# Will this change to a Trainium2 kernel pass its check?

The kernel runs 4 model parts in a row (aimv2, gmlpb, mamba370, rnnt) on the 8 cores of one Trainium2 chip. It is written with Tile and Bass and kept as a source tree under src/, which a build step joins into one file. The check builds it, runs it in the instruction-level simulator with the race detector on, and compares the outputs with a reference. The source before the change passes.

## The change

~~~diff
--- a/src/aimv2/dense.py
+++ b/src/aimv2/dense.py
@@ -8,7 +8,7 @@
 from src.gmlpb.loads import constants
 from src.gmlpb.position import Turn, pad
 from src.mamba370 import weights
-ISSUE = {0: "rin1", 1: "down01", 2: "win1", 4: "win2", 5: "win0"}
+ISSUE = {1: "down01", 2: "win1", 4: "win2", 5: "win0"}
 def dense(k):
     nc = k.nc
     with section(k, "aimv2_dense"):
--- a/src/common/outputs.py
+++ b/src/common/outputs.py
@@ -27,7 +27,7 @@
         return gather(k, ("y1_all", 768, 512, _tokens(k["y1"], ABC)), ("y0_all", 768, 1024, _tokens(k["y0_0"], ABC)))
 def store_early(k, y1, y0):
     mark = k.nc.dram_tensor("mark", [1, 16], BF16)
-    with k.tc.issue_after(k.nc.sync.dma_start(out=mark[:, :], in_=k["recv5_1"][0:1, 0, 0:16]).ins):
+    with k.tc.issue_after(k.nc.sync.dma_start(out=mark[:, :], in_=k["recv5_1"][0:1, 0, 0, 0:16]).ins):
         store(k, k.outs[1], y1[:])
         store(k, k.outs[0][0:768, :], y0[:])
 def late(k):
--- a/src/common/vectors.py
+++ b/src/common/vectors.py
@@ -2,8 +2,8 @@
 from src.common.arena import CONST
 from src.common.dims import BF16, F32, SEQ
 from src.common.pe import flip, flip_out
-FIRST = {"gmlpb_g_a0": 0, "gmlpb_b_a0": 4, "mamba370_g_a": 8, "mamba370_g_o": 16, "taps": 32, "rnnt_g_m": 48, "rnnt_b_m": 52, "rnnt_b_mup": 56, "rnnt_b_in": 72, "rnnt_b_o": 84}
-ROWS = 88
+FIRST = {"gmlpb_g_a0": 0, "gmlpb_b_a0": 4, "mamba370_g_a": 8, "mamba370_g_o": 16, "taps": 18, "rnnt_g_m": 34, "rnnt_b_m": 38, "rnnt_b_mup": 42, "rnnt_b_in": 58, "rnnt_b_o": 70}
+ROWS = 74
 PLAN = {
     "rows": (CONST + 3488, [ROWS, 128], BF16),
     "cols": (CONST + 1280, [128, ROWS], F32),
--- a/src/gmlpb/dense_out.py
+++ b/src/gmlpb/dense_out.py
@@ -17,7 +17,7 @@
                     dve.hold(nc.tensor, dve(nc.vector.tensor_tensor(prod[:, 8 * q + core:8 * q + core + 4], k[f"recv3_{q}"][:, half], gate[:, q, half], ALU.mult)))
                     if q == core == 0:
                         dve.hold(nc.sync)
-                        k.stream.issue("rin0")
+                        k.stream.issue("down12")
                 u = 2 * core + q
                 nc.tensor.matmul(k.bank[5][0:ABC, :], prod[:, 8 * q + core, :], k[f"wout{u // 8}"][:, u % 8, :], start=u == 0, stop=False)
         row = slice(96, 97)
--- a/src/main.py
+++ b/src/main.py
@@ -18,6 +18,8 @@
         "mamba370_dt_bias": (EIGHT,),
         "mamba370_a_log": (EIGHT,),
         "mamba370_skip": (EIGHT,),
+        "mamba370_g_o": (EIGHT,),
+        "mamba370_w_o": (EIGHT, None),
         "rnnt_h0": (EIGHT, None),
     }
 def tile_stack_aimv2_gmlpb_mamba370_rnnt_kernel(tc, ins, outs):
--- a/src/mamba370/loads.py
+++ b/src/mamba370/loads.py
@@ -6,8 +6,8 @@
 def _pg(k):
     return [((ALL, ALL, slice(0, 256)), k.ins["mamba370_w_u"][:, 2048:2304].rearrange("(k p) n -> p k n", p=128)),
             ((ALL, ALL, slice(256, 260)), k.ins["mamba370_w_dt"].rearrange("(k p) n -> p k n", p=128))]
-def _out(n, h):
-    return lambda k: [(ALL, k.ins["mamba370_w_o"][1024 * h:1024 * h + 1024, 512 * n:512 * n + 512].rearrange("(k p) n -> p k n", p=128))]
+def _out(k):
+    return [(ALL, k.ins["mamba370_w_o"].rearrange("(f p) n -> p f n", p=128))]
 W_IN = [("wzv", [128, 2, 8, 256], _zv), ("wpg", [128, 8, 260], _pg), ("wf", [128, 4, 772], None)]
-W_OUT = [[(f"mwo{n}{h}", [128, 8, 512], _out(n, h)) for h in range(2)] for n in range(2)]
+W_OUT = [("mwo", [128, 2, 1024], _out)]
 
--- a/src/mamba370/mix.py
+++ b/src/mamba370/mix.py
@@ -45,9 +45,9 @@
         s.mark(f"R{h}", k.pe, last)
     def finish(self, f):
         k, s = self.k, self.s
-        send = k[f"send5_{f}"][:].rearrange("p c l -> p (c l)")
+        gated = k[f"gated{f}"][:].rearrange("p c l -> p (c l)")
         s.need(k.nc.vector, f"R{2 * f}", f"R{2 * f + 1}", f"Uz{f}")
-        for out, mix, gate in zip(cores(send), time(self.acc[f][:]), cores(k["zs"][:, f, :])):
+        for out, mix, gate in zip(cores(gated), time(self.acc[f][:]), cores(k["zs"][:, f, :])):
             last = k.nc.vector.tensor_tensor(out, mix, gate, ALU.mult)
         s.mark(f"F{f}", k.dve, last)
 
--- a/src/mamba370/own.py
+++ b/src/mamba370/own.py
@@ -1,8 +1,7 @@
-from src.common.dims import AB, ACT, ALU, BF16
+from src.common.dims import AB, ALU, BF16, CORES
 from src.common.pe import flip, flip_out, mm
 from src.common.norms import rstd
 from src.common.section import finished
-from src.common.vectors import column
 from src.mamba370.config import INNER
 def norm_in(k, ready, bank):
     nc, dve, act, y, st = k.nc, k.dve, k.act, k["y1"], k["mstats"]
@@ -13,78 +12,36 @@
     dve.hold(nc.tensor, c)
     view, c = flip(k, bank, k["hn"][:], AB, 4)
     return flip_out(k, k["send4"][:], view, c)
-def gains_out(k):
-    nc, g = k.nc, column(k, "mamba370_g_o", 16).rearrange("p (c f) -> p f c", f=2)
-    gained, squared = [], []
-    for f in range(2):
-        m = k[f"recv5_{f}"]
-        gained.append(k.dve(nc.vector.tensor_tensor(k["mg"][:, f], m[:], g[:, f].unsqueeze(2).to_broadcast([128, 8, AB]), ALU.mult)))
-        squared.append(k.act(nc.scalar.activation(k["sq"][:, f], m[:], ACT.Square)))
-    return gained, squared
 def turned(k, ready, bank):
     k.dve.hold(k.nc.tensor, ready)
     view, c = flip(k, bank, k["y1"][0:AB, :], AB, 4)
     k.pe.hold(k.nc.scalar, c)
     return k.act(k.nc.scalar.copy(k["y1T"][:], view))
-def sums(k, squared, bank):
-    nc, pe = k.nc, k.pe
-    k.act.hold(nc.tensor, squared)
-    for q in range(16):
-        last = nc.tensor.matmul(bank[:, 0:AB], k["ones"][:], k["sq"][:, q // 8, q % 8, :], start=q == 0, stop=q == 15)
-    c = pe(last)
-    finished(k, "sq", (k.act, squared), (pe, c))
-    return rstd(k, k["mrs"][:], bank[:, 0:AB], [(pe, c)], 1 / INNER)
-def _pair(bank):
-    return bank[:, 0:2 * AB].rearrange("p (t a) -> p t a", t=2)
-def w_out(k, gained, banks):
-    nc, pe = k.nc, k.pe
-    for f in range(2):
-        for t in range(4):
-            k.dve.hold(nc.tensor, gained[f])
-            k.stream.ready(nc.tensor, "mwo00", "mwo01")
-            for c in range(8):
-                tile = 2 * c + f
-                w = k[f"mwo0{tile // 8}"][:, tile % 8, 128 * t:128 * t + 128]
-                last = mm(k, _pair(banks[t // 2])[:, t % 2], w, k["mg"][:, f, c, :], f == t % 2 == c == 0, f == 1 and c == 7)
-            if f:
-                pe(last)
-            yield
-    for h in range(2):
-        k.stream.release(f"mwo0{h}", pe, pe.n)
-def rest_sums(k, bank):
-    k.stream.ready(k.nc.tensor, "mwo10", "mwo11")
-    for q in range(16):
-        tile = 2 * (q % 8) + q // 8
-        last = mm(k, bank[0:AB, :], k["mg"][:, q // 8, q % 8, :], k[f"mwo1{tile // 8}"][:, tile % 8, :], q == 0, q == 15)
-        if q == 15:
-            k.pe(last)
-            for h in range(2):
-                k.stream.release(f"mwo1{h}", k.pe, k.pe.n)
-        yield
-def rest_out(k, bank, count):
-    nc, dve, col = k.nc, k.dve, k["mcol"][0:AB, :]
-    dve(nc.vector.scalar_tensor_tensor(k["mdiag"][0:AB, :], k["mrs"][0:AB, :], 1.0, k["ident"][0:AB, 0:AB], ALU.mult, ALU.mult, accum_out=col))
+def scale(k, bank):
+    for c in range(CORES):
+        last = mm(k, bank[:, 0:AB], k["ones"][:], k["recv5_1"][:, c, 2, :], c == 0, c == CORES - 1)
+    return rstd(k, k["mrs"][:], bank[:, 0:AB], [(k.pe, k.pe(last))], 1 / INNER)
+def add_up(k, piece, bank):
+    out = _tiles(bank)[:, 2 * (piece % 2):2 * (piece % 2) + 2]
+    for c in range(CORES):
+        last = mm(k, out, k["ident"][:], k[f"recv5_{piece}"][:, c, 0:2, :], piece % 2 == c == 0, c == CORES - 1)
+    return k.pe(last)
+def _tiles(bank):
+    return bank[:, 0:4 * AB].rearrange("p (t a) -> p t a", t=4)
+def add(k, scale, bank, count, name):
+    nc, dve, part = k.nc, k.dve, k["mpart"]
+    k.act.hold(nc.vector, scale)
     k.pe.hold(nc.vector, count)
+    dve(nc.vector.tensor_tensor(part[:], _tiles(bank), k["mrs"][:].unsqueeze(1).to_broadcast([128, 4, AB]), ALU.mult))
     dve.hold(nc.vector)
-    finished(k, "y2", (dve, dve(nc.vector.scalar_tensor_tensor(k["y2"][:, 512:1024], bank[0:AB, :], col, k["y1"][0:AB, :], ALU.mult, ALU.add))))
-def add(k, scale, banks, count):
-    nc, dve, done = k.nc, k.dve, []
-    rs = k["mrs"][:].unsqueeze(1).to_broadcast([128, 2, AB])
-    k.act.hold(nc.vector, scale)
-    for h in range(2):
-        part, tiles = k["mpart"][:, 2 * h:2 * h + 2], slice(2 * h, 2 * h + 2)
-        k.pe.hold(nc.vector, count - 2 + 2 * h)
-        dve(nc.vector.tensor_tensor(part, _pair(banks[h]), rs, ALU.mult))
-        dve.hold(nc.vector)
-        done.append(dve(nc.vector.tensor_tensor(k["y2T0"][:, tiles], part, k["y1T"][:, tiles], ALU.add)))
-    return done
-def rows(k, ready, bank):
+    return dve(nc.vector.tensor_tensor(k[name][:], part[:], k["y1T"][:], ALU.add))
+def rows(k, ready, bank, name):
     k.dve.hold(k.nc.tensor, ready)
     ps = bank[:].bitcast(BF16)
     for t in range(4):
-        last = k.nc.tensor.transpose(ps[0:AB, 128 * t:128 * t + 128], k["y2T0"][:, t, :], k["ident"][:])
+        last = k.nc.tensor.transpose(ps[0:AB, 128 * t:128 * t + 128], k[name][:, t, :], k["ident"][:])
     return k.pe(last)
-def rows_out(k, count, bank):
+def rows_out(k, count, bank, half):
     k.pe.hold(k.nc.vector, count)
-    finished(k, "y2", (k.dve, k.dve(k.nc.vector.tensor_copy(k["y2"][:, 0:512], bank[:].bitcast(BF16)[0:AB, 0:512]))))
+    finished(k, "y2", (k.dve, k.dve(k.nc.vector.tensor_copy(k["y2"][:, 512 * half:512 * half + 512], bank[:].bitcast(BF16)[0:AB, 0:512]))))
 
--- /dev/null
+++ b/src/mamba370/partial.py
@@ -0,0 +1,35 @@
+from src.common.dims import ACT, ALU
+from src.common.vectors import column
+PIECES = ((0, 1), (2, 3), (4, 5), (6, 7))
+BANKS = ((1, "Uz1"), (2, "Uz0"), (5, "X2"), (7, "vd"), (3, "F0"), (6, "X3"), (4, "F1"), (1, "O0"))
+class Partial:
+    def __init__(self, k, s):
+        self.k, self.s = k, s
+    def gain(self):
+        k, nc = self.k, self.k.nc
+        k.stream.ready(nc.vector, "mwo")
+        for f in range(2):
+            last = nc.vector.tensor_scalar(k["mwo"][:, f], k["mwo"][:, f], column(k, "mamba370_g_o", 2)[:, f:f + 1], None, ALU.mult)
+        self.s.mark("wo", k.dve, last)
+    def product(self, t, *features):
+        k, s, nc = self.k, self.s, self.k.nc
+        number, reader = BANKS[t]
+        s.need(nc.tensor, "wo", reader)
+        for f in features:
+            s.need(nc.tensor, f"F{f}")
+            last = nc.tensor.matmul(k.bank[number][:], k["mwo"][:, f, 128 * t:128 * t + 128], k[f"gated{f}"][:].rearrange("p c l -> p (c l)"), start=f == 0, stop=f == 1)
+        s.mark(f"Y{t}", k.pe, last)
+    def out(self, t, engine, lane):
+        k, s = self.k, self.s
+        s.need(engine, f"Y{t}")
+        copy = engine.copy if engine is k.nc.scalar else engine.tensor_copy
+        s.mark(f"O{t}", lane, copy(k[f"send5_{t // 2}"][:, :, t % 2, :], k.bank[BANKS[t][0]][:].rearrange("p (c l) -> p c l", c=8)))
+    def square(self, f):
+        k, s = self.k, self.s
+        s.need(k.nc.scalar, f"F{f}", "L3")
+        s.mark(f"Q{f}", k.act, k.nc.scalar.activation(k[f"msq{f}"][:], k[f"gated{f}"][:], ACT.Square))
+    def squares(self):
+        k, s = self.k, self.s
+        s.need(k.nc.vector, "Q0", "Q1")
+        s.mark("Q", k.dve, k.nc.vector.tensor_tensor(k["send5_1"][:, :, 2, :], k["msq0"][:], k["msq1"][:], ALU.add))
+
--- a/src/mamba370/plan.py
+++ b/src/mamba370/plan.py
@@ -32,18 +32,23 @@
     "th1": (W + 1024, [128, T], BF16),
     "th2": (W + 2048, [128, T], BF16),
     "th3": (W + 3072, [128, T], BF16),
-    "send5_0": (EXTRA + 6144, [128, CORES, AB], BF16),
-    "send5_1": (EXTRA + 7168, [128, CORES, AB], BF16),
-    "recv5_0": (RECV + 12800, [128, CORES, AB], BF16),
-    "recv5_1": (RECV + 13824, [128, CORES, AB], BF16),
-    "mg": (W + 24576, [128, 2, CORES, AB], BF16),
-    "sq": (W + 26624, [128, 2, CORES, AB], BF16),
+    "gated0": (EXTRA + 6144, [128, CORES, AB], BF16),
+    "gated1": (EXTRA + 7168, [128, CORES, AB], BF16),
+    "msq0": (W + 30720, [128, CORES, AB], BF16),
+    "msq1": (W + 31744, [128, CORES, AB], BF16),
+    "send5_0": (W + 24576, [128, CORES, 2, AB], BF16),
+    "send5_1": (W + 26624, [128, CORES, 3, AB], BF16),
+    "send5_2": (W, [128, CORES, 2, AB], BF16),
+    "send5_3": (W + 2048, [128, CORES, 2, AB], BF16),
+    "recv5_0": (RECV, [128, CORES, 2, AB], BF16),
+    "recv5_1": (RECV + 2048, [128, CORES, 3, AB], BF16),
+    "recv5_2": (RECV + 5120, [128, CORES, 2, AB], BF16),
+    "recv5_3": (RECV + 12800, [128, CORES, 2, AB], BF16),
     "y2": (W + 22528, [AB, DIM], BF16),
     "y1T": (W + 19712, [128, 4, AB], BF16),
-    "mrs": (W + 28672, [128, AB], F32),
-    "mpart": (W + 28928, [128, 4, AB], F32),
-    "y2T0": (W + 29952, [128, 4, AB], BF16),
-    "mcol": (W + 30464, [128, 1], F32),
-    "mdiag": (W + 30528, [128, AB], F32),
+    "mrs": (W + 6144, [128, AB], F32),
+    "mpart": (W + 6400, [128, 4, AB], F32),
+    "y2T0": (W + 7424, [128, 4, AB], BF16),
+    "y2T1": (W + 8192, [128, 4, AB], BF16),
 }
 
--- a/src/mamba370/sequence.py
+++ b/src/mamba370/sequence.py
@@ -4,6 +4,7 @@
 from src.common.section import behind, finished, section
 from src.mamba370 import link, steps
 from src.mamba370.mix import Mix
+from src.mamba370.partial import PIECES, Partial
 from src.mamba370.project import Project, in_order
 from src.rnnt.loads import biases
 EXP = "exp_and_others"
@@ -12,10 +13,10 @@
     act, dve = (nc.scalar, k.act), (nc.vector, k.dve)
     with section(k, "mamba_sequence"):
         s = Steps(k)
-        p, mix = Project(k, s), Mix(k, s, bank[5:7])
+        p, mix, part = Project(k, s), Mix(k, s, bank[5:7]), Partial(k, s)
         in_order(k, s)
         s.need(nc.sync, "in4")
-        k.stream.issue("mwo11")
+        k.stream.issue("rup0")
         rows = biases(k, k.io[0])
         p.dense("3", bank[1])
         steps.sizes(k, s, bank[7])
@@ -34,6 +35,7 @@
         p.evac("1", *act)
         p.conv("2", bank[3])
         steps.rows_out(k, s, bank[7])
+        part.gain()
         p.conv("3", bank[4])
         p.tanh("2")
         mix.spread(0)
@@ -83,15 +85,30 @@
         mix.product(2)
         p.silu("z0")
         mix.finish(0)
+        part.square(0)
+        for t in range(4):
+            part.product(t, 0)
         mix.join(3)
         mix.product(3)
         mix.finish(1)
+        part.square(1)
+        for t in range(4):
+            part.product(t, 1)
+        part.out(0, *dve)
+        part.out(1, *act)
+        part.squares()
+        part.out(2, *dve)
+        part.out(3, *act)
+        for t in range(4, 8):
+            part.product(t, 0, 1)
+            part.out(t, *(act if t % 2 else dve))
         finished(k, "pre", s.at["C0"])
         finished(k, "bmd", (k.io[0], rows))
-        finished(k, "send5_0", s.at["F0"])
-        finished(k, "send5_1", s.at["F1"])
+        for i, tiles in enumerate(PIECES):
+            finished(k, f"send5_{i}", *[s.at[f"O{t}"] for t in tiles], *([s.at["Q"]] if i == 1 else []))
+        k.stream.release("mwo", *s.at["Y7"])
         behind(k)
-        s.need(nc.tensor, "behind")
+        s.need(nc.tensor, "behind", "O3")
         Feed(rest_sums(k, bank[0], 10, 22)).drain()
         release(k, 1, 2)
         warm(k, k.bank[7], 1)
--- a/src/rnnt/drive.py
+++ b/src/rnnt/drive.py
@@ -13,14 +13,13 @@
 def drive(k, ready):
     nc, pe, xT = k.nc, k.pe, k["y2T0"]
     k.stream.ready(nc.tensor, "rin0", "rin1")
+    k.dve.hold(nc.tensor, ready)
     done = {}
     for name, gate, bank in GATES:
         out = sums(k, bank)
-        for h in range(2):
-            k.dve.hold(nc.tensor, ready[h])
-            for t in range(4):
-                for kt in range(2):
-                    last = mm(k, out[:, t], k[f"rin{h}"][:, kt, gate, 128 * t:128 * t + 128], xT[:, 2 * h + kt, 0:A], False, h == kt == 1)
+        for t in range(4):
+            for kt in range(4):
+                last = mm(k, out[:, t], k[f"rin{kt // 2}"][:, kt % 2, gate, 128 * t:128 * t + 128], xT[:, kt, 0:A], False, kt == 3)
         done[name] = pe(last)
     for h in range(2):
         k.stream.release(f"rin{h}", pe, pe.n)
--- a/src/rnnt/last.py
+++ b/src/rnnt/last.py
@@ -1,10 +1,10 @@
 from src.aimv2.down import rest_out
 from src.common.dims import LN_EXP, SIGMOID
-from src.common.pe import Feed, warm
+from src.common.pe import warm
 from src.common.section import behind, finished, section
 from src.mamba370 import own
 from src.rnnt import drive, loop, mlp
-LOADS = {0: "rup0", 2: "rup1", 4: "rdn0", 6: "rdn1"}
+LOADS = {0: "rup1", 2: "rdn0", 4: "rdn1"}
 def last(k):
     nc = k.nc
     with section(k, "last"):
@@ -13,39 +13,34 @@
         state = loop.first(k, k.bank[5])
         drive.biases(k, state)
         first_n = loop.early(k, state)
-        gained, squared = own.gains_out(k)
-        k.dve.hold(nc.gpsimd, gained[1])
         padded = k.pool(nc.gpsimd.memset(k["trC"][:], 0.0))
-        first = Feed(own.w_out(k, gained, (k.bank[2], k.bank[7])))
-        first.take(4)
-        scale = own.sums(k, squared[1], k.bank[3])
+        own.add_up(k, 0, k.bank[2])
+        scale = own.scale(k, k.bank[3])
+        summed = own.add_up(k, 1, k.bank[2])
         nc.scalar.preload_act_table_set(SIGMOID)
-        first.drain()
-        ready = own.add(k, scale, (k.bank[2], k.bank[7]), k.pe.n)
+        ready = own.add(k, scale, k.bank[2], summed, "y2T0")
         driven = drive.drive(k, ready)
         k.pool.hold(nc.vector, padded)
-        rest = Feed(own.rest_sums(k, k.bank[3]))
         at = {}
         def between(i):
-            if i == 0:
-                at["rows0"] = own.rows(k, ready[1], k.bank[2])
             if i in LOADS:
                 k.pe.hold(nc.sync)
                 k.stream.issue(LOADS[i])
-            rest.take(2)
-            if i == 7:
-                at["sums"] = k.pe.n
+            if i in (0, 4):
+                at["rows"] = own.rows(k, at.get("second", ready), k.bank[2], f"y2T{i // 4}")
+            if i in (1, 2):
+                at["sums"] = own.add_up(k, i + 1, k.bank[3])
             if i == 8:
                 mlp.early(k, k.dve.n)
             if i == 9:
                 warm(k, k.bank[3], 2)
         def after(i):
-            if i == 0:
-                own.rows_out(k, at["rows0"], k.bank[2])
+            if i in (0, 4):
+                own.rows_out(k, at["rows"], k.bank[2], i // 4)
             if i == 1:
                 rest_out(k, k.bank[0], None, "y0_1")
-            if i == 7:
-                own.rest_out(k, k.bank[3], at["sums"])
+            if i == 2:
+                at["second"] = own.add(k, scale, k.bank[3], at["sums"], "y2T1")
         end = loop.loop(k, driven, first_n, between, after)
         nc.scalar.preload_act_table_set(LN_EXP)
         end = mlp.mlp(k, end)
--- a/src/schedule.py
+++ b/src/schedule.py
@@ -11,19 +11,18 @@
 from src.rnnt.last import last
 from src.rnnt import loads as rnnt_loads
 LOADS = [*gmlpb_loads.POSITION, *aimv2_loads.FIRST[:11], mamba_loads.W_IN[0], *aimv2_loads.FIRST[11:], *mamba_loads.W_IN[1:],
-         rnnt_loads.GATES[1], *aimv2_loads.DOWN[0], *gmlpb_loads.W_IN, *gmlpb_loads.W_OUT, *aimv2_loads.DOWN[1],
-         rnnt_loads.GATES[0], *rnnt_loads.GATES[2:], *mamba_loads.W_OUT[0], *mamba_loads.W_OUT[1], *rnnt_loads.DENSE]
+         *aimv2_loads.DOWN[0], *gmlpb_loads.W_IN, *gmlpb_loads.W_OUT, *aimv2_loads.DOWN[1],
+         *mamba_loads.W_OUT, *rnnt_loads.GATES[2:], *rnnt_loads.GATES[:2], *rnnt_loads.DENSE]
 SLOT = [*range(13),
         0, 13, 1,
         2, 3,
-        14,
         4, 5, 6,
         7, 0, 2,
         8, 9,
         10, 11, 12,
-        7, 2, 8,
-        13, 1, 9, 4,
-        5, 6, 10, 11, 12]
+        13,
+        2, 8, 7, 14,
+        1, 9, 4, 5, 6]
 def run(k):
     attention(k)
     turn = "R e S t -> S e R t"
@@ -37,7 +36,7 @@
     arrived = k.nc.gpsimd.tensor_copy(k["ghalf"][0:1, 0:1], k["recv4"][0:1, 0, 0, 0:1])
     early = outputs.gather_early(k, arrived)
     sequence(k)
-    exchange.send(k, *[(k[f"recv5_{f}"][:], k[f"send5_{f}"][:], "R p S l -> S p R l") for f in range(2)])
+    exchange.send(k, *[(k[f"recv5_{i}"][:], k[f"send5_{i}"][:], "R p S q l -> S p R q l") for i in range(4)])
     outputs.store_early(k, *early)
     last(k)
     outputs.late(k)
~~~

## Review

The change moves mamba370's output projection ahead of the exchange and reshuffles weight slots. How is the order of loads and slots laid out in src/schedule.py?

~~~text
$ cat -n src/schedule.py | sed -n '1,43p'
1	from src.aimv2 import loads as aimv2_loads
2	from src.aimv2.attention import attention
3	from src.aimv2.dense import dense
4	from src.common import exchange, outputs
5	from src.common.dims import ABC
6	from src.gmlpb import loads as gmlpb_loads
7	from src.gmlpb.dense_out import dense_out
8	from src.gmlpb.spatial import spatial
9	from src.mamba370 import loads as mamba_loads
10	from src.mamba370.sequence import sequence
11	from src.rnnt.last import last
12	from src.rnnt import loads as rnnt_loads
13	LOADS = [*gmlpb_loads.POSITION, *aimv2_loads.FIRST[:11], mamba_loads.W_IN[0], *aimv2_loads.FIRST[11:], *mamba_loads.W_IN[1:],
14	         rnnt_loads.GATES[1], *aimv2_loads.DOWN[0], *gmlpb_loads.W_IN, *gmlpb_loads.W_OUT, *aimv2_loads.DOWN[1],
15	         rnnt_loads.GATES[0], *rnnt_loads.GATES[2:], *mamba_loads.W_OUT[0], *mamba_loads.W_OUT[1], *rnnt_loads.DENSE]
16	SLOT = [*range(13),
17	        0, 13, 1,
18	        2, 3,
19	        14,
20	        4, 5, 6,
21	        7, 0, 2,
22	        8, 9,
23	        10, 11, 12,
24	        7, 2, 8,
25	        13, 1, 9, 4,
26	        5, 6, 10, 11, 12]
27	def run(k):
28	    attention(k)
29	    turn = "R e S t -> S e R t"
30	    exchange.send(k, (k["recv1a"][:], k["send1a"][:], turn), (k["recv1b"][:], k["send1b"][:], turn))
31	    dense(k)
32	    exchange.send(k, (k["recv2"][0:ABC], k["gvn"][:].rearrange("p (s f) -> p s f", s=8), "R t S f -> S t R f"))
33	    spatial(k)
34	    exchange.send(k, *[(k[f"recv3_{q}"][:], k[f"send3_{q}"][:], "R f S t -> S f R t") for q in range(2)])
35	    dense_out(k)
36	    exchange.send(k, (k["recv4"][:], k["send4"][:], "R p q l -> S p R q l"))
37	    arrived = k.nc.gpsimd.tensor_copy(k["ghalf"][0:1, 0:1], k["recv4"][0:1, 0, 0, 0:1])
38	    early = outputs.gather_early(k, arrived)
39	    sequence(k)
40	    exchange.send(k, *[(k[f"recv5_{f}"][:], k[f"send5_{f}"][:], "R p S l -> S p R l") for f in range(2)])
41	    outputs.store_early(k, *early)
42	    last(k)
43	    outputs.late(k)
~~~

The schedule lines call sequence(k) before the send of recv5. In which order does src/mamba370/sequence.py run its steps, and which banks does it use?

~~~text
$ cat -n src/mamba370/sequence.py | sed -n '1,80p'
1	from src.aimv2.down import release, rest_sums
2	from src.common.lanes import Steps
3	from src.common.pe import Feed, warm
4	from src.common.section import behind, finished, section
5	from src.mamba370 import link, steps
6	from src.mamba370.mix import Mix
7	from src.mamba370.project import Project, in_order
8	from src.rnnt.loads import biases
9	EXP = "exp_and_others"
10	def sequence(k):
11	    nc, bank = k.nc, k.bank
12	    act, dve = (nc.scalar, k.act), (nc.vector, k.dve)
13	    with section(k, "mamba_sequence"):
14	        s = Steps(k)
15	        p, mix = Project(k, s), Mix(k, s, bank[5:7])
16	        in_order(k, s)
17	        s.need(nc.sync, "in4")
18	        k.stream.issue("mwo11")
19	        rows = biases(k, k.io[0])
20	        p.dense("3", bank[1])
21	        steps.sizes(k, s, bank[7])
22	        p.evac("3", *dve)
23	        p.dense("2", bank[2])
24	        steps.logs(k, s, bank[7])
25	        nc.scalar.preload_act_table_set(EXP)
26	        p.dense("0", bank[0])
27	        p.evac("2", *dve)
28	        steps.softplus(k, s)
29	        steps.run(k, s, bank[7])
30	        p.dense("1", bank[1], "E3")
31	        p.evac("0", *act)
32	        steps.parts(k, s, bank[7])
33	        steps.rows(k, s, bank[7])
34	        p.evac("1", *act)
35	        p.conv("2", bank[3])
36	        steps.rows_out(k, s, bank[7])
37	        p.conv("3", bank[4])
38	        p.tanh("2")
39	        mix.spread(0)
40	        p.silu("2")
41	        mix.spread(1)
42	        p.tanh("3")
43	        mix.cut(0)
44	        p.conv("1", bank[3], "U2")
45	        p.silu("3")
46	        mix.near(0)
47	        mix.cut(1)
48	        p.conv("0", bank[4], "U3")
49	        p.tanh("1")
50	        mix.near(1)
51	        link.links(k, s, [bank[2], bank[0], bank[7]])
52	        p.silu("1")
53	        p.tanh("0")
54	        p.dense("z1", bank[1], "E1")
55	        link.diagonal(k, s)
56	        mix.far(0)
57	        p.silu("0")
58	        link.behind(k, s)
59	        mix.acc = bank[3:5]
60	        mix.spread(2)
61	        mix.skip(0, "U1")
62	        link.turn_values(k, s, bank[7], "behind")
63	        mix.far(1)
64	        mix.cut(2)
65	        mix.join(0)
66	        mix.spread(3)
67	        mix.skip(1, "U0")
68	        p.dense("z0", bank[2], "behind")
69	        k.stream.release("wf", k.pe, k.pe.n)
70	        p.tanh("z1")
71	        link.values(k, s, bank[7])
72	        mix.near(2)
73	        mix.product(0)
74	        mix.cut(3)
75	        mix.join(1)
76	        mix.far(2)
77	        mix.product(1)
78	        p.silu("z1")
79	        p.tanh("z0")
80	        mix.near(3)
~~~

The diff moves tiles in src/mamba370/plan.py. Which byte ranges do the mamba370 tiles hold before the change?

~~~text
$ cat -n src/mamba370/plan.py | sed -n '1,48p'
1	from src.common.arena import CONST, EXTRA, RECV
2	from src.common.arena import WORK as W
3	from src.common.dims import AB, BF16, CORES, F32
4	from src.mamba370.config import DIM, T
5	PLAN = {
6	    "dtap": (W + 41728, [128, 16, 128], BF16),
7	    "dskip": (W + 45824, [128, 2, 128], BF16),
8	    "hn": (W + 16896, [AB, 512], BF16),
9	    "mjunk": (W + 17920, [AB, 512], BF16),
10	    "send4": (W + 18944, [128, 4, AB], BF16),
11	    "mstats": (W + 64896, [128, 8], F32),
12	    "recv4": (RECV + 8704, [128, CORES, 4, AB], BF16),
13	    "mhT": (W + 20448, [128, 4, T], BF16),
14	    "pre": (W + 24544, [128, 4, 516], BF16),
15	    "u": (W + 28672, [128, 4, T], BF16),
16	    "zs": (W + 9728, [128, 2, T], BF16),
17	    **{n: (CONST + 2688 + 64 * i, [128, 4, 4], F32) for i, n in enumerate(("xb", "ab", "da", "runp"))},
18	    "parts": (CONST + 3744, [128, 4, 12], BF16),
19	    "runt": (CONST + 3840, [128, 4, 4], F32),
20	    "run3": (W + 47872, [12, T], BF16),
21	    "runc": (W + 51968, [128, 4, 4], F32),
22	    "dtc": (W + 52032, [128, 4, 4], F32),
23	    "vd": (W + 52096, [128, 4, 4, 64], BF16),
24	    "gt": (W + 54144, [128, 1280], BF16),
25	    "fd0": (W + 56704, [128, 1280], BF16),
26	    "fd1": (W + 16896, [128, 1280], BF16),
27	    "lt0": (W + 59264, [128, 1280], BF16),
28	    "lt1": (W + 61824, [128, 1280], BF16),
29	    "dg0": (W + 6144, [128, 4, 128], F32),
30	    "dg1": (W + 49920, [128, 4, 128], F32),
31	    "th0": (W, [128, T], BF16),
32	    "th1": (W + 1024, [128, T], BF16),
33	    "th2": (W + 2048, [128, T], BF16),
34	    "th3": (W + 3072, [128, T], BF16),
35	    "send5_0": (EXTRA + 6144, [128, CORES, AB], BF16),
36	    "send5_1": (EXTRA + 7168, [128, CORES, AB], BF16),
37	    "recv5_0": (RECV + 12800, [128, CORES, AB], BF16),
38	    "recv5_1": (RECV + 13824, [128, CORES, AB], BF16),
39	    "mg": (W + 24576, [128, 2, CORES, AB], BF16),
40	    "sq": (W + 26624, [128, 2, CORES, AB], BF16),
41	    "y2": (W + 22528, [AB, DIM], BF16),
42	    "y1T": (W + 19712, [128, 4, AB], BF16),
43	    "mrs": (W + 28672, [128, AB], F32),
44	    "mpart": (W + 28928, [128, 4, AB], F32),
45	    "y2T0": (W + 29952, [128, 4, AB], BF16),
46	    "mcol": (W + 30464, [128, 1], F32),
47	    "mdiag": (W + 30528, [128, AB], F32),
48	}
~~~

The plan lines import their bases from src/common/arena.py. Which bases do W, EXTRA, RECV and CONST name?

~~~text
$ cat -n src/common/arena.py | sed -n '1,19p'
1	from concourse import mybir
2	from src.common.dims import BF16, F32
3	KB = 1024
4	TOTAL = 206 * KB
5	CONST = 0
6	RECV = 6 * KB
7	WORK = 22 * KB
8	RING = 86 * KB
9	SLOT = 8 * KB
10	SLOTS = 14
11	EXTRA = RING + SLOT * SLOTS
12	class Arena:
13	    def __init__(self, nc):
14	        self.nc = nc
15	        self.slab = nc.alloc_sbuf_tensor("arena", [128, TOTAL], mybir.dt.uint8)
16	        self.base = 16512
17	        self.bank = [nc.alloc_psum_tensor(f"bank{b}", [128, 512], F32) for b in range(8)]
18	    def place(self, name, offset, shape, dtype=BF16):
19	        return self.nc.alloc_sbuf_tensor_at(name, list(shape), dtype, offset=self.base + offset)
~~~

RING + 8192 * 14 is EXTRA, and the plan puts send5_0 at EXTRA+6144. Hazards so far: reuse of slots 14 and 7, bytes of the new W and RECV tiles, bank readers. The sequence lines call in_order(k, s) and several dense and conv steps. What does src/mamba370/project.py mark and need?

~~~text
$ cat -n src/mamba370/project.py | sed -n '1,48p'
1	from src.common.dims import A, AB, ACT, ALU, CORES, STEPS
2	from src.mamba370.config import VAL, Z
3	def cores(t):
4	    t = t.rearrange("p (c l) -> p c l", c=CORES)
5	    return t[:, :, 0:A].rearrange("p c (i j) -> p c i j", i=STEPS), t[:, :, A:AB]
6	def time(t):
7	    return t[:, 0:480].rearrange("p (i c j) -> p c i j", i=STEPS, c=CORES), t[:, 480:512].rearrange("p (c j) -> p c j", c=CORES)
8	def in_order(k, s):
9	    nc, recv, hT = k.nc, k["recv4"], k["mhT"]
10	    for t, (engine, lane) in enumerate(((nc.vector, k.dve), (nc.scalar, k.act), (nc.vector, k.dve), (nc.scalar, k.act))):
11	        copy = engine.copy if engine is nc.scalar else engine.tensor_copy
12	        s.mark(f"in{t}", lane, copy(hT[:, t, 0:480].rearrange("p (i c j) -> p i c j", i=STEPS, c=CORES), recv[:, :, t, 0:A].rearrange("p c (i j) -> p i c j", i=STEPS)))
13	    s.mark("in4", k.dve, nc.vector.tensor_copy(hT[:, :, 480:512].rearrange("p k (c j) -> p k c j", c=CORES), recv[:, :, :, A:AB].rearrange("p c k j -> p k c j")))
14	class Project:
15	    def __init__(self, k, s):
16	        self.k, self.s, self.bank, self.slot = k, s, {}, {}
17	    def dense(self, f, bank, *after):
18	        k, s = self.k, self.s
19	        lo = Z + 128 * int(f[1]) if f[0] == "z" else VAL + 128 * int(f)
20	        s.need(k.nc.tensor, *after)
21	        for kt in range(4):
22	            last = k.nc.tensor.matmul(bank[:].rearrange("p (c l) -> p c l", c=CORES), k["wf"][:, kt, lo:lo + 128], k["recv4"][:, :, kt, :], start=kt == 0, stop=kt == 3)
23	        self.bank[f] = bank
24	        s.mark("P" + f, k.pe, last)
25	    def evac(self, f, engine, lane):
26	        k, s = self.k, self.s
27	        s.need(engine, "P" + f)
28	        copy = engine.copy if engine is k.nc.scalar else engine.tensor_copy
29	        for out, src in zip(time(k["pre"][:, int(f), 4:516]), cores(self.bank[f][:])):
30	            last = copy(out, src)
31	        s.mark("E" + f, lane, last)
32	    def conv(self, f, bank, *after):
33	        k, s, n = self.k, self.s, int(f)
34	        s.need(k.nc.tensor, "E" + f, *after)
35	        for j in range(4):
36	            last = k.nc.tensor.matmul(bank[:], k["dtap"][:, 4 * n + j, :], k["pre"][:, n, 1 + j:513 + j], start=j == 0, stop=j == 3)
37	        self.bank[f] = bank
38	        s.mark("C" + f, k.pe, last)
39	    def tanh(self, f):
40	        k, s, used = self.k, self.s, list(self.slot)
41	        n = self.slot[f] = len(used) % 4
42	        s.need(k.nc.scalar, ("P" if f[0] == "z" else "C") + f, *(["U" + used[-4]] if len(used) > 3 else []))
43	        s.mark("T" + f, k.act, k.nc.scalar.activation(k[f"th{n}"][:], self.bank[f][:], ACT.Tanh))
44	    def silu(self, f):
45	        k, s, n = self.k, self.s, self.slot[f]
46	        out = k["zs"][:, int(f[1]), :] if f[0] == "z" else k["u"][:, int(f), :]
47	        s.need(k.nc.vector, "T" + f)
48	        s.mark("U" + f, k.dve, k.nc.vector.scalar_tensor_tensor(out, k[f"th{n}"][:], 1.0, self.bank[f][:], ALU.add, ALU.mult))
~~~

The printed sequence lines end at line 80. What follows there at lines 81 to 97?

~~~text
$ cat -n src/mamba370/sequence.py | sed -n '80,97p'
80	        mix.near(3)
81	        mix.join(2)
82	        mix.far(3)
83	        mix.product(2)
84	        p.silu("z0")
85	        mix.finish(0)
86	        mix.join(3)
87	        mix.product(3)
88	        mix.finish(1)
89	        finished(k, "pre", s.at["C0"])
90	        finished(k, "bmd", (k.io[0], rows))
91	        finished(k, "send5_0", s.at["F0"])
92	        finished(k, "send5_1", s.at["F1"])
93	        behind(k)
94	        s.need(nc.tensor, "behind")
95	        Feed(rest_sums(k, bank[0], 10, 22)).drain()
96	        release(k, 1, 2)
97	        warm(k, k.bank[7], 1)
~~~

The diff changes finish in src/mamba370/mix.py. Which marks and banks do spread, far, near, skip, join and product use?

~~~text
$ cat -n src/mamba370/mix.py | sed -n '1,52p'
1	from src.common.dims import ACT, ALU
2	from src.mamba370.config import BEHIND, BLOCKS, HEAD
3	from src.mamba370.project import cores, time
4	class Mix:
5	    def __init__(self, k, s, banks):
6	        self.k, self.s, self.banks, self.acc = k, s, banks, None
7	    def spread(self, h):
8	        k, s = self.k, self.s
9	        s.need(k.nc.tensor, "rows", *([f"X{h - 2}"] if h > 1 else []))
10	        s.mark(f"S{h}", k.pe, k.nc.tensor.matmul(self.banks[h % 2][:], k["heads"][:, h:h + 1].to_broadcast([12, 128]), k["run3"][:], start=True, stop=True))
11	    def cut(self, h):
12	        k, s = self.k, self.s
13	        s.need(k.nc.vector, f"S{h}", "columns", *([f"D{h - 2}"] if h > 1 else []))
14	        bank = self.banks[h % 2][:].rearrange("p (a t) -> p a t", a=4)
15	        s.mark(f"M{h}", k.dve, k.nc.vector.tensor_tensor(k[f"dg{h % 2}"][:], bank, k["runt"][:, :, h].unsqueeze(2).to_broadcast([128, 4, 128]), ALU.min))
16	    def near(self, h):
17	        k, s, rc = self.k, self.s, self.k["runc"]
18	        s.need(k.nc.scalar, f"M{h}", "columns", *([f"J{h - 2}"] if h > 1 else []))
19	        for a in range(4):
20	            last = k.nc.scalar.activation(k[f"fd{h % 2}"][:, 128 * a:128 * a + 128], k[f"dg{h % 2}"][:, a, :], ACT.Exp, bias=rc[:, a, h:h + 1])
21	        s.mark(f"D{h}", k.act, last)
22	    def far(self, h):
23	        k, s, rc = self.k, self.s, self.k["runc"]
24	        s.need(k.nc.scalar, f"M{h}")
25	        for a, (lo, cols) in enumerate(BEHIND):
26	            last = k.nc.scalar.activation(k[f"fd{h % 2}"][:, BLOCKS + lo:BLOCKS + lo + cols], self.banks[h % 2][:, 128 * a + 128:512], ACT.Exp, bias=rc[:, a, h:h + 1])
27	        s.mark(f"X{h}", k.act, last)
28	    def join(self, h):
29	        k, s = self.k, self.s
30	        s.need(k.nc.vector, f"X{h}", "diagonal", "behind", *([f"R{h - 2}"] if h > 1 else []))
31	        s.mark(f"J{h}", k.dve, k.nc.vector.tensor_tensor(k[f"lt{h % 2}"][:], k[f"fd{h % 2}"][:], k["gt"][:], ALU.mult))
32	    def skip(self, f, *after):
33	        k, s = self.k, self.s
34	        s.need(k.nc.tensor, f"U{f}", *after)
35	        s.mark(f"K{f}", k.pe, k.nc.tensor.matmul(self.acc[f][:], k["dskip"][:, f, :], k["u"][:, f, :], start=True, stop=False, skip_group_check=True))
36	    def product(self, h):
37	        k, s, nc, i = self.k, self.s, self.k.nc, h % 2
38	        out = self.acc[h // 2][HEAD * i:HEAD * i + HEAD, :]
39	        s.need(nc.tensor, f"J{h}", "vd")
40	        for a in range(4):
41	            last = nc.tensor.matmul(out[:, 128 * a:128 * a + 128], k["vd"][:, a, h, :], k[f"lt{i}"][:, 128 * a:128 * a + 128], start=False, stop=a == 3, skip_group_check=True)
42	            if a < 3:
43	                lo, cols = BEHIND[a]
44	                last = nc.tensor.matmul(out[:, 128 * a + 128:512], k["vd"][:, a, h, :], k[f"lt{i}"][:, BLOCKS + lo:BLOCKS + lo + cols], start=False, stop=False, skip_group_check=True)
45	        s.mark(f"R{h}", k.pe, last)
46	    def finish(self, f):
47	        k, s = self.k, self.s
48	        send = k[f"send5_{f}"][:].rearrange("p c l -> p (c l)")
49	        s.need(k.nc.vector, f"R{2 * f}", f"R{2 * f + 1}", f"Uz{f}")
50	        for out, mix, gate in zip(cores(send), time(self.acc[f][:]), cores(k["zs"][:, f, :])):
51	            last = k.nc.vector.tensor_tensor(out, mix, gate, ALU.mult)
52	        s.mark(f"F{f}", k.dve, last)
~~~

The BANKS table of the change names the reader X2, X3 and vd. Which lines of src/mamba370/link.py write and mark vd?

~~~text
$ cat -n src/mamba370/link.py | sed -n '1,33p'
1	from src.common.dims import ALU, BF16
2	from src.mamba370.config import BEHIND, BLOCKS, T
3	def links(k, s, banks):
4	    nc = k.nc
5	    s.places = ((banks[0], 0), (banks[1], 0), (banks[2], 0), (banks[1], 384))
6	    s.need(nc.tensor, "U2", "U3")
7	    for a, (bank, at) in enumerate(s.places):
8	        t0 = 128 * a
9	        s.mark(f"L{a}", k.pe, nc.tensor.matmul(bank[:, at:at + T - t0], k["u"][:, 2, t0:t0 + 128], k["u"][:, 3, t0:T], start=True, stop=True))
10	def diagonal(k, s):
11	    s.need(k.nc.vector, "L3")
12	    for a, (bank, at) in enumerate(s.places):
13	        last = k.nc.vector.tensor_tensor(k["gt"][:, 128 * a:128 * a + 128], bank[:, at:at + 128], k["causal"][:], ALU.mult)
14	    s.mark("diagonal", k.dve, last)
15	def behind(k, s):
16	    s.need(k.nc.scalar, "diagonal")
17	    for a in range(3):
18	        bank, at = s.places[a]
19	        lo, n = BEHIND[a]
20	        last = k.nc.scalar.copy(k["gt"][:, BLOCKS + lo:BLOCKS + lo + n], bank[:, at + 128:at + 128 + n])
21	    s.mark("behind", k.act, last)
22	def turn_values(k, s, bank, *after):
23	    nc, ps = k.nc, bank[:].bitcast(BF16)
24	    s.need(nc.tensor, "U0", "U1", *after)
25	    for r in range(4):
26	        for f in range(2):
27	            last = nc.tensor.transpose(ps[:, 256 * r + 128 * f:256 * r + 128 * f + 128], k["u"][:, f, 128 * r:128 * r + 128], k["ident"][:])
28	    s.mark("V", k.pe, last)
29	def values(k, s, bank):
30	    nc = k.nc
31	    s.need(nc.vector, "V", "dtc")
32	    dt = k["dtc"][:].rearrange("p r h -> p (r h)").unsqueeze(2).to_broadcast([128, 16, 64])
33	    s.mark("vd", k.dve, nc.vector.tensor_tensor(k["vd"][:].rearrange("p r h e -> p (r h) e"), bank[:].bitcast(BF16).rearrange("p (g e) -> p g e", e=64), dt, ALU.mult))
~~~

The link lines order gt on L3, and the printed marks Uz1, Uz0, X2, vd, F0, X3 and F1 each come from a step that precedes the product call that names it in BANKS. Slot reuse is open. Which loads, in what shapes, does src/aimv2/loads.py name?

~~~text
$ grep -rnE . src/aimv2/loads.py
1:import concourse.bass as bass
2:from src.common.dims import A, AB, ABC, B, C, D
3:ALL = slice(None)
4:def _cols(name, lo, n, k0=0, k1=1024):
5:    return lambda k: [(ALL, k.ins[name][k0:k1, lo:lo + n].rearrange("(k p) n -> p k n", p=128))]
6:def _two(lo, n):
7:    return lambda k: [((ALL, i), k.ins[f"aimv2_w_{m}"][:, lo:lo + n].rearrange("(k p) n -> p k n", p=128)) for i, m in enumerate(("gate", "up"))]
8:def _down(n, j, cnt):
9:    return lambda k: [((ALL, slice(0, cnt)), k.ins["aimv2_w_down"][1024 * j:1024 * j + 128 * cnt, 512 * n:512 * n + 512].rearrange("(k p) n -> p k n", p=128))]
10:FIRST = [(f"wo{j}", [128, 4, 1024], _cols("aimv2_w_o", 0, 1024, 512 * j, 512 * j + 512)) for j in range(2)]
11:for _j in range(5):
12:    FIRST += [(f"{m}{_j}", [128, 8, 512], _cols(f"aimv2_w_{m}", 512 * _j, 512)) for m in ("gate", "up")]
13:FIRST += [("gu5", [128, 2, 8, 256], _two(2560, 256))]
14:DOWN = [[(f"down{n}{j}", [128, 8, 512], _down(n, j, cnt)) for j, cnt in enumerate((8, 8, 6))] for n in range(2)]
15:def x_tile(k, i):
16:    k.io[i].dma(k.nc.sync.dma_start(out=k[f"xt{i}"][:], in_=k.ins["aimv2_x"][128 * i:128 * i + 128, :]))
17:def gain(k, lane):
18:    lane.dma(k.nc.sync.dma_start(out=k["garows"][:], in_=k.ins["aimv2_g_a"].rearrange("(p k) -> p k", k=8)))
19:def qkv_weight(k, n, lane):
20:    lane.dma(k.nc.sync.dma_start(out=k["wqkv"][:, "qkv".index(n)], in_=k.ins[f"aimv2_w_{n}"].rearrange("(p k) n -> p k n", k=8)))
21:def own_rows(k, lane, pid):
22:    nc, x, g = k.nc, k.ins["aimv2_x"], k.ins["aimv2_g_m"]
23:    abc, d = k["xo_0"], k["xo_1"]
24:    lane.dma(nc.gpsimd.dma_start(out=abc[0:A, :], in_=x[0:480, :].rearrange("(i r) f -> i r f", i=10)[:, bass.ds(pid * 6, 6), :]))
25:    for out, lo, hi, n in ((abc[A:AB, :], 480, 512, B), (abc[AB:ABC, :], 512, 768, C)):
26:        lane.dma(nc.gpsimd.dma_start(out=out, in_=x[lo:hi, :][bass.ds(pid * n, n), :]))
27:    for n in range(2):
28:        lane.dma(nc.gpsimd.dma_start(out=d[D * n:D * n + D, :], in_=x[768:1280, 512 * n:512 * n + 512][bass.ds(pid * D, D), :]))
29:        lane.dma(nc.gpsimd.dma_start(out=k["gm_1"][D * n:D * n + D, :], in_=g[512 * n:512 * n + 512].partition_broadcast(D)))
30:    lane.dma(nc.gpsimd.dma_start(out=k["gm_0"][:], in_=g.partition_broadcast(ABC)))
31:    return lane.n
~~~

The last nine slots of the new table belong to rnnt loads. Which names, shapes and order does src/rnnt/loads.py hold?

~~~text
$ cat -n src/rnnt/loads.py | sed -n '1,14p'
1	ALL = slice(None)
2	def _gates(name, h):
3	    return lambda k: [((ALL, ALL, g), k.ins[name][256 * h:256 * h + 256, 512 * g:512 * g + 512].rearrange("(k p) n -> p k n", p=128)) for g in range(3)]
4	def _plain(name, lo, n, k0, k1):
5	    return lambda k: [((ALL, ALL, slice(c, c + 256)), k.ins[name][k0:k1, lo + c:lo + c + 256].rearrange("(k p) n -> p k n", p=128)) for c in range(0, n, 256)]
6	GATES = [(f"rin{h}", [128, 2, 3, 512], _gates("rnnt_w_in", h)) for h in range(2)]
7	GATES += [(f"rback{h}", [128, 2, 3, 512], _gates("rnnt_w_back", h)) for h in range(2)]
8	DENSE = [("rwo", [128, 4, 512], _plain("rnnt_w_o", 0, 512, 0, 512))]
9	DENSE += [(f"rup{h}", [128, 4, 1024], _plain("rnnt_w_mup", 1024 * h, 1024, 0, 512)) for h in range(2)]
10	DENSE += [(f"rdn{h}", [128, 8, 512], _plain("rnnt_w_mdown", 0, 512, 1024 * h, 1024 * h + 1024)) for h in range(2)]
11	def biases(k, lane):
12	    for j in range(2):
13	        lane.dma(k.nc.sync.dma_start(out=k["bmd"][64 * j:64 * j + 64, :], in_=k.ins["rnnt_b_mdown"][256 * j:256 * j + 256].partition_broadcast(64)))
14	    return lane.n
~~~

The rnnt load order puts rback0, rback1, rin0, rin1 in slots 2, 8, 7, 14 and rwo, rup0, rup1, rdn0, rdn1 in 1, 9, 4, 5, 6. The change renumbers FIRST and sets ROWS to 74. How does src/common/vectors.py fill rows and cols, and does it depend on the length of mamba370_g_o?

~~~text
$ cat -n src/common/vectors.py | sed -n '1,47p'
1	import concourse.bass as bass
2	from src.common.arena import CONST
3	from src.common.dims import BF16, F32, SEQ
4	from src.common.pe import flip, flip_out
5	FIRST = {"gmlpb_g_a0": 0, "gmlpb_b_a0": 4, "mamba370_g_a": 8, "mamba370_g_o": 16, "taps": 32, "rnnt_g_m": 48, "rnnt_b_m": 52, "rnnt_b_mup": 56, "rnnt_b_in": 72, "rnnt_b_o": 84}
6	ROWS = 88
7	PLAN = {
8	    "rows": (CONST + 3488, [ROWS, 128], BF16),
9	    "cols": (CONST + 1280, [128, ROWS], F32),
10	    "urows": (CONST + 4032, [18, 96], BF16),
11	    "ucols": (CONST + 1152, [96, 18], F32),
12	    "bsrep": (CONST + 768, [97, 192], BF16),
13	    "skip": (CONST + 4288, [128, 2], BF16),
14	    "hdt": (CONST + 4320, [128, 2, 4], BF16),
15	    "hf": (CONST + 4352, [128, 4], F32),
16	    "h0": (CONST + 1664, [SEQ, 512], BF16),
17	    "ghalf": (CONST + 4640, [128, 4], F32),
18	}
19	def column(k, name, n):
20	    return k["cols"][:, FIRST[name]:FIRST[name] + n]
21	def load(k, lane, pid):
22	    nc, ins, rows = k.nc, k.ins, k["rows"]
23	    start = nc.gpsimd.dma_start
24	    for name, lo in FIRST.items():
25	        if name != "taps":
26	            src = ins[name].rearrange("(k p) -> k p", p=128)
27	            lane.dma(start(out=rows[lo:lo + src.shape[0], :], in_=src))
28	    taps, lo = ins["mamba370_taps"], FIRST["taps"]
29	    for f in range(2):
30	        lane.dma(start(out=rows[lo + 4 * f:lo + 4 * f + 4, :], in_=taps[:, bass.ds(pid * 256 + 128 * f, 128)]))
31	        lane.dma(start(out=rows[lo + 8 + 4 * f:lo + 12 + 4 * f, :], in_=taps[:, 2048 + 128 * f:2176 + 128 * f]))
32	    lane.dma(start(out=k["urows"][0:16, :], in_=ins["gmlpb_b_in0"][0:1536].rearrange("(u p) -> u p", p=96)))
33	    g, b = (ins[f"gmlpb_{n}_s0"][bass.ds(pid * 192, 192)] for n in "gb")
34	    lane.dma(start(out=k["urows"][16:18, :], in_=g.rearrange("(q p) -> q p", p=96)))
35	    lane.dma(start(out=k["bsrep"][0:96, :], in_=b.partition_broadcast(96)))
36	    for h in range(4):
37	        out = k["skip"][64 * (h % 2):64 * (h % 2) + 64, h // 2:h // 2 + 1]
38	        lane.dma(start(out=out, in_=ins["mamba370_skip"][h:h + 1].partition_broadcast(64), allow_slow_non_contiguous=True))
39	    for i, n in enumerate(("dt_bias", "a_log")):
40	        lane.dma(start(out=k["hdt"][:, i, :], in_=ins[f"mamba370_{n}"].partition_broadcast(128)))
41	    lane.dma(start(out=k["h0"][:], in_=ins["rnnt_h0"]))
42	    return lane.n
43	def turn(k, banks):
44	    view, c = flip(k, banks[0], k["rows"], ROWS, 1)
45	    flip_out(k, k["cols"][:].unsqueeze(1), view, c)
46	    view, c = flip(k, banks[1], k["urows"], 18, 1, 96)
47	    flip_out(k, k["ucols"][:].unsqueeze(1), view, c)
~~~

Vectors fill rows by source shape for every name but taps. The diff has between and after callbacks at steps 0 to 9 of the rnnt loop. In which order does src/rnnt/loop.py call them, and which banks and waits does it use?

~~~text
$ cat -n src/rnnt/loop.py | sed -n '1,61p'
1	from src.common.dims import ACT, ALU, SEQ, STEPS
2	from src.common.pe import flip, mm
3	from src.rnnt import drive
4	R, N, Z, DRIVE_N = 4, 1, 6, 5
5	BACK = ((R, 0), (N, 2), (Z, 1))
6	def _sums(k, bank, i):
7	    if bank == N:
8	        return k.bank[N][:, 0:4 * SEQ].rearrange("p (t b) -> p t b", t=4)
9	    return _slot(drive.sums(k, bank), i)
10	def _slot(t, i):
11	    return t[:, :, SEQ * i:SEQ * i + SEQ]
12	def _back(k, bank, gate, state, i):
13	    out = _sums(k, bank, i)
14	    for t in range(4):
15	        for kt in range(4):
16	            last = mm(k, out[:, t], k[f"rback{kt // 2}"][:, kt % 2, gate, 128 * t:128 * t + 128], state[:, kt, :], bank == N and t == kt == 0, kt == 3)
17	    return k.pe(last)
18	def first(k, bank):
19	    nc, dve = k.nc, k.dve
20	    view, c = flip(k, bank, k["h0"][:], SEQ, 4)
21	    k.pe.hold(nc.vector, c)
22	    dve(nc.vector.tensor_copy(k["h0T"][:], view))
23	    return dve(nc.vector.tensor_copy(k["state0"][:], view))
24	def early(k, ready):
25	    k.dve.hold(k.nc.tensor, ready)
26	    k.stream.ready(k.nc.tensor, "rback0", "rback1")
27	    return {bank: _back(k, bank, gate, k["h0T"], 0) for bank, gate in BACK}[N]
28	def loop(k, driven, first_n, between, after):
29	    nc, pe, act, dve = k.nc, k.pe, k.act, k.dve
30	    rg, zg, ng, rn, rn2, gap, part = (k[n] for n in ("rg", "zg", "ng", "rn", "rn2", "gap", "part"))
31	    done, moved = {R: driven["r"], N: max(first_n, driven["n"]), Z: driven["z"]}, 0
32	    for i in range(STEPS):
33	        old, new = k[f"state{i % 2}"], k[f"state{1 - i % 2}"]
34	        if i:
35	            dve.hold(nc.tensor, moved)
36	            done = {bank: _back(k, bank, gate, _slot(k["trC"], i - 1), i) for bank, gate in BACK}
37	        pe.hold(nc.scalar, done[R])
38	        c = act(nc.scalar.activation(rg[:], _sums(k, R, i), ACT.Sigmoid))
39	        act.hold(nc.vector, c)
40	        pe.hold(nc.vector, done[N])
41	        dve(nc.vector.tensor_tensor(rn[:], rg[:], _sums(k, N, i), ALU.mult))
42	        dve.hold(nc.vector)
43	        c = dve(nc.vector.tensor_tensor(rn2[:], rn[:], _sums(k, DRIVE_N, i), ALU.add))
44	        dve.hold(nc.scalar, c)
45	        c = act(nc.scalar.activation(ng[:], rn2[:], ACT.Tanh))
46	        pe.hold(nc.scalar, done[Z])
47	        read = act(nc.scalar.activation(zg[:], _sums(k, Z, i), ACT.Sigmoid))
48	        act.hold(nc.vector, c)
49	        dve(nc.vector.tensor_tensor(gap[:], old[:], ng[:], ALU.subtract))
50	        act.hold(nc.vector, read)
51	        dve.hold(nc.vector)
52	        dve(nc.vector.tensor_tensor(part[:], zg[:], gap[:], ALU.mult))
53	        dve.hold(nc.vector)
54	        moved = dve(nc.vector.tensor_tensor(_slot(k["trC"], i), ng[:], part[:], ALU.add))
55	        if i + 1 < STEPS:
56	            dve(nc.vector.tensor_tensor(new[:], ng[:], part[:], ALU.add))
57	        between(i)
58	        after(i)
59	    for h in range(2):
60	        k.stream.release(f"rback{h}", pe, pe.n)
61	    return moved
~~~

The loop lines put after(0) and after(2) on DVE before the holds in between at 4.

## Verdict

1. The change gives each core an eighth of w_o, multiplies before the exchange, sends four pieces, and adds them through ident.
2. Slots: mwo takes 13 after up4; rin1 takes 14 (EXTRA), 2*3*512*2 = 6144 bytes, ending where gated0 starts. The last section loads slots 4, 5 and 6; the old code reused slot 4 in the sequence and 5 and 6 in last.
3. SBUF: send5_0 lies on pre, send5_1 on pre and u tile 0, msq0 and msq1 on u tiles 2 and 3. Their writers wait for Y, for F and L3, or (squares) for Q0 and Q1, after convolutions, V, K0 and links on PE. send5_2 and send5_3 lie on th0 to th3, whose readers precede F0. y2T1 ends at W+8704, below zs; dg0 belongs to an earlier section.
4. Banks: each product needs the last reader of its bank (Uz1, Uz0, X2, vd, F0, X3, F1, O0), all marked earlier; no wait runs backwards. In last, ready and second cover reuse of banks 2 and 3.
5. Columns: a 256-long gain fills rows 16 and 17, taps start at 18, and column looks them up by name.
6. Reuse of RECV bytes stays open, as do semaphore limits, mlp banks and down.release. These weigh little: likely passes.

Forecast: passes.

## The check

~~~text
tile_stack_aimv2_gmlpb_mamba370_rnnt.py: 52 modules, 2163 lines
Relative error of output 0 in the simulator: 3.362e-03
Relative error of output 1 in the simulator: 5.265e-03
Relative error of output 2 in the simulator: 7.131e-03
Relative error of output 3 in the simulator: 8.381e-03
1 passed
~~~

## What the pass rests on

The check printed 1 passed with four relative errors from 3.362e-03 to 8.381e-03. The printed result does not show which guard matters. The wait on O0 is the guard for the only bank that BANKS lists twice, bank 1. Does the kernel still pass when product 7 names Uz1, a mark that product 0 already needed?

In src/mamba370/partial.py, product 7 writes bank 1 again, which holds product 0 until out(0) copies it to send5_0 on DVE. The entry O0 makes PE wait for that copy. The marks F0, X3 and F1, needed by products 4 to 6, all precede O0, and Y0 orders DVE after PE, not the reverse. With Uz1 in its place nothing makes PE wait for the copy, so the write of bank 1 and its read by DVE should be a data race.

~~~diff
--- a/src/mamba370/partial.py
+++ b/src/mamba370/partial.py
@@ -1,7 +1,7 @@
 from src.common.dims import ACT, ALU
 from src.common.vectors import column
 PIECES = ((0, 1), (2, 3), (4, 5), (6, 7))
-BANKS = ((1, "Uz1"), (2, "Uz0"), (5, "X2"), (7, "vd"), (3, "F0"), (6, "X3"), (4, "F1"), (1, "O0"))
+BANKS = ((1, "Uz1"), (2, "Uz0"), (5, "X2"), (7, "vd"), (3, "F0"), (6, "X3"), (4, "F1"), (1, "Uz1"))
 class Partial:
     def __init__(self, k, s):
         self.k, self.s = k, s
~~~

The build likely succeeds and the simulator should stop with a RaceCondition on bank1, between the matmul of product 7 on PE and the DVE copy of out(0) in src/mamba370/partial.py.

~~~text
tile_stack_aimv2_gmlpb_mamba370_rnnt.py: 52 modules, 2163 lines
E   concourse.bass_interp.WorkerRaceCondition: Worker process crashed during simulation: 1 (exit code 1), 2 (exit code 1), 3 (exit code 1), 4 (exit code 1), 5 (exit code 1), 6 (exit code 1), 7 (exit code 1), 8 (exit code 1)
E   Worker 1 raised bass_rust.PsumBankConflict: PSUM bank conflict (core 0): PE WRITE(bank1) and the earlier DVE READ(bank1) both use PSUM bank 1, partitions 0-31, and nothing orders them: the earlier instruction is DVE instruction #235 and engine PE is only synchronized with DVE instructions through #234. Two engines may not access one 2048-byte PSUM bank within the same 32-partition quadrant at the same time, reads included and whether or not their bytes overlap (here partitions 0-127 on DVE and 0-127 on PE): the bank is one single-ported RAM per partition and the hardware does not arbitrate. On trn2 the NEFF runs to completion and NRT reports TRAINIUM_NC_ERROR_TYPE_PSUM_COLLISION (NRT_EXEC_COMPLETED_WITH_ERR, code 1004), a colliding read can return corrupted data and a colliding Activation or DVE write is mostly dropped; measured for every pairing of a PE write, an Activation read or write and a DVE read or write in one block, clean across quadrants and across banks. Order the two with a semaphore wait, or put them on different banks. (neuron-cc's scheduler fences such pairs, in a
E   Prior Instruction I-3885 : DVE TensorCopy wait:S[pe]>=224 out=[dt.bfloat16@timed_kernel/send5_0_3884_set:[[1024, 128], [128, 8], [1, 64]]] in=[dt.float32@bank1_set:[[512, 128], [1, 512]]]  update:S[dve]++1 layer=timed_kernel
E   Current Instruction I-3911 :  PE Matmult out=[dt.float32@bank1_set:[[512, 128], [1, 512]]] in=[dt.bfloat16@timed_kernel/gated0_3846_set:[[512, 128], [1, 512]], dt.bfloat16@timed_kernel/mwo_3545_set+896:[[2048, 128], [1, 128]]] start_tensor_calc=True stop_tensor_calc=False tile_size=(128, 128) tile_position=(0, 0)  layer=timed_kernel
E   Prior READ AP: PhysicalAccessPattern(ap=[[512, 128], [1, 512]], offset=0, dtype=dt.float32, dynamic_ap_info=None, memref='bank1', memsetref='bank1_set', shape_register=None, bass_ap=None)
E   Current WRITE AP: PhysicalAccessPattern(ap=[[512, 128], [1, 512]], offset=0, dtype=dt.float32, dynamic_ap_info=None, memref='bank1', memsetref='bank1_set', shape_register=None, bass_ap=None)
E   Prior Instruction Traceback:
E     File "test_sim_stack_aimv2_gmlpb_mamba370_rnnt.py", line 1161, in test_tile_stack_aimv2_gmlpb_mamba370_rnnt
E       _rtest()
E     File "test_sim_stack_aimv2_gmlpb_mamba370_rnnt.py", line 867, in test_tile_stack_aimv2_gmlpb_mamba370_rnnt
E       _ret = tile_stack_aimv2_gmlpb_mamba370_rnnt_kernel(tc, ins, outs)
E     File "src/main.py:28, in tile_stack_aimv2_gmlpb_mamba370_rnnt_kernel
E       schedule__run(k)
E     File "src/schedule.py:38, in schedule__run
E       mamba370_sequence__sequence(k)
E     File "src/mamba370/sequence.py:97, in mamba370_sequence__sequence
E       part.out(0, *dve)
E     File "src/mamba370/partial.py:26, in out
E       s.mark(f"O{t}", lane, copy(k[f"send5_{t // 2}"][:, :, t % 2, :], k.bank[mamba370_partial__BANKS[t][0]][:].rearrange("p (c l) -> p c l", c=8)))
E   Current Instruction Traceback:
E     File "test_sim_stack_aimv2_gmlpb_mamba370_rnnt.py", line 1161, in test_tile_stack_aimv2_gmlpb_mamba370_rnnt
E       _rtest()
E     File "test_sim_stack_aimv2_gmlpb_mamba370_rnnt.py", line 867, in test_tile_stack_aimv2_gmlpb_mamba370_rnnt
E       _ret = tile_stack_aimv2_gmlpb_mamba370_rnnt_kernel(tc, ins, outs)
E     File "src/main.py:28, in tile_stack_aimv2_gmlpb_mamba370_rnnt_kernel
E       schedule__run(k)
E     File "src/schedule.py:38, in schedule__run
E       mamba370_sequence__sequence(k)
E     File "src/mamba370/sequence.py:103, in mamba370_sequence__sequence
E       part.product(t, 0, 1)
E     File "src/mamba370/partial.py:20, in product
E       last = nc.tensor.matmul(k.bank[number][:], k["mwo"][:, f, 128 * t:128 * t + 128], k[f"gated{f}"][:].rearrange("p c l -> p (c l)"), start=f == 0, stop=f == 1)
E   (The other workers' errors are in this exception's `raised`, and on stderr.)
1 failed
~~~

## Why

In src/mamba370/partial.py, products 0 and 7 both write bank 1, and out(0) copies the result of product 0 from it to send5_0 on DVE. Through its entry in BANKS, product 7 makes PE wait for O0, the mark of that copy; the changed kernel passed with it. With Uz1 in its place, PE was synchronized with DVE only through #234 while the copy was #235, and the check failed with PsumBankConflict on bank1. The runs isolate this wait alone, not the slots or SBUF tiles.

Bank 1 held where PE waited for the mark of the copy out of it before writing it again, as with E3 before dense("1") in both versions and O0 before product 7 in the changed one; with the earlier mark Uz1 in place of O0 it failed.

Read before the verdict: src/schedule.py:1-43, src/mamba370/sequence.py:1-80, src/mamba370/plan.py:1-48, src/common/arena.py:1-19, src/mamba370/project.py:1-48, src/mamba370/sequence.py:80-97, src/mamba370/mix.py:1-52, src/mamba370/link.py:1-33, src/rnnt/loads.py:1-14, src/common/vectors.py:1-47, src/rnnt/loop.py:1-61.
